# Will this change to a Trainium2 kernel pass its check?

The kernel runs 3 model parts in a row (siglip, confl, internlm) on the 8 cores of one Trainium2 chip. It is written with Tile and Bass and kept as a source tree under src/, which a build step joins into one file. The check builds it, runs it in the instruction-level simulator with the race detector on, and compares the outputs with a reference. The source before the change passes.

## The change

~~~diff
--- a/src/common/outputs.py
+++ b/src/common/outputs.py
@@ -4,10 +4,9 @@
         out = full[256 * h : 256 * h + 256, w * g : w * g + w].rearrange("(u r i) w -> r u i w", u=2, r=8)
         part = src[32 * g : 32 * g + 32, :].rearrange_multi_partition("(u i) w -> u i w", u=2)
         nc.gpsimd.remote_dma_broadcast_einops(out, part, remote_sem=sem, local_sem=s.sent, repeat="R u i w -> S R u i w")
-def send_blocks(nc, s, full, src, sem):
-    out = full.rearrange("(r i) (q w) -> r i q w", r=8, q=8)
+def send_blocks(nc, s, every, src, sem):
     part = src.rearrange_multi_partition("(q i) w -> q i w", q=8)
-    nc.gpsimd.remote_dma_broadcast_einops(out, part, remote_sem=sem, local_sem=s.sent, repeat="R q i w -> S R i q w")
+    nc.gpsimd.remote_dma_broadcast_einops(every, part, remote_sem=sem, local_sem=s.sent, repeat="R q i w -> S (R i) q w")
 def store(eng, out, full):
     view = lambda t: t.rearrange("(p r) c -> p (r c)", p=128)
     eng.dma_start(out=view(out), in_=view(full))
--- a/src/common/plan.py
+++ b/src/common/plan.py
@@ -23,6 +23,7 @@
                 ("recv0", [128, 2, 1152], BF), ("recv1", [128, 2, 1152], BF), ("hid0", [128, 5, 256], BF), ("hid1", [128, 5, 256], BF))
     yield chain(22528, 50176, ("h1", [128, 9, 512], BF), ("xnat", [128, 4, 1152], BF), ("xn1_0", [128, 1152], BF), ("xn1_1", [128, 1152], BF),
                 ("st1", [128, 4, 3, 6], F), ("mv1", [128, 4, 2], F), ("nx1", [128, 2, 2], F), ("nw1", [128, 2, 2, 2], F), ("x64", [64, 1152], BF))
+    yield chain(50176, 55296, ("y2all", [128, 8, 256], BF))
     yield chain(55296, 67776, ("qT", [128, 2, 512], BF), ("kT", [128, 2, 512], BF), ("V", [128, 4, 144], BF), ("P", [128, 3, 512], BF),
                 ("PT", [128, 2, 512], BF), ("mixT", [128, 2, 512], BF), ("sm", [128, 4, 4], F))
     yield chain(67776, 86272, ("cs", [128, 2, 4, 32], BF), ("cexp", [128, 8, 128], BF), ("cosT", [128, 512], BF), ("sinT", [128, 512], BF), ("swap", [128, 128], BF),
@@ -42,6 +43,6 @@
     yield chain(128480, 144864, ("iw_qkv", [128, 16, 512], BF))
     yield chain(175584, SLAB, ("kTc", [128, 128, 128], BF), ("ics", [128, 2, 64], BF))
     yield chain(55296, 67776, ("rowS", [1, 5632], BF))
-    yield chain(191968, 208352, ("rowT", [1, 1920], BF))
+    yield chain(191968, 208352, ("rowT", [1, 1920], BF), ("sg_qkv", [128, 3, 9, 144], BF))
     yield chain(86272, 94464, ("normS", [128, 2, 288], BF), ("normL", [128, 8, 256], BF))
 
--- a/src/schedule.py
+++ b/src/schedule.py
@@ -16,8 +16,8 @@
 ACT = mybir.ActivationFunctionType
 BF = mybir.dt.bfloat16
 TAIL = "junk hI it1 it2 rot vN snew qb qI sT im isum iP iPb idiag iPT hall1 ident ident32 ics iw_qkv kTc xown recv0 sel selg brow st mv tot nw tmp0 normO gsum y1_0 y1_1"
-LAST = "vN idiag iPT v0 v1 v2 v3 mixI iw_o part0 recv0 perm y1_1 sel y2"
-LATER = "y2 mixI y1_0 hI it1 it2 rot vN snew qb qI sT im isum iP iPb idiag iPT".split()
+LAST = "vN idiag iPT v0 v1 v2 v3 mixI iw_o part0 recv0 perm y1_1 sel y2 y2all"
+LATER = "y2 y2all mixI y1_0 hI it1 it2 rot vN snew qb qI sT im isum iP iPb idiag iPT".split()
 def prologue(nc, a, s, stream, ins, vs, vc, vt):
     splan.vectors(vs, ins)
     vectors.load(nc.scalar, vs, a["rowS"], s.vec_in)
@@ -163,7 +163,7 @@
         a.place(table)
     s, stream = Sems(tc), Stream(tc)
     vs, vc, vt = vectors.Vectors(), vectors.Columns(), vectors.Vectors()
-    full = [nc.dram_tensor(f"full{i}", list(o.shape), BF) for i, o in enumerate(outs)]
+    full = [nc.dram_tensor(f"full{i}", list(o.shape), BF) for i, o in enumerate(outs[0:2])]
     with tc.tile_critical(name="blocks", done={(s.fin, 1): a.listed(None, range(8), LATER) + [full[0][:, :]]}):
         prologue(nc, a, s, stream, ins, vs, vc, vt)
         later_loads(nc, a, s, stream, ins)
@@ -178,13 +178,13 @@
             nc.sync.wait_ge(sem, n)
         nc.sync.nop().then_inc(s.fin1, 1)
     outputs.store(nc.sync, outs[1], full[1])
-    with tc.tile_critical(name="last", done={(s.fin2, 1): a.listed(LAST, (0, 1, 2, 3, 5, 6)) + [full[2][:, :]]}):
+    with tc.tile_critical(name="last", done={(s.fin2, 1): a.listed(LAST, (0, 1, 2, 3, 5, 6))}):
         mix.values(nc, a, s, stream)
         mix.project(nc, a, s, stream)
         mix.collect(nc, a, s, 7)
-        outputs.send_blocks(nc, s, full[2], a["y2"][:, :], s.last)
+        outputs.send_blocks(nc, s, a["y2all"][:, :, :], a["y2"][:, :], s.last)
         nc.gpsimd.wait_ge(s.sent, 16 * (1 + 24 + 12 + 16 + 1 + 1))
         nc.gpsimd.wait_ge(s.last, 16)
         nc.gpsimd.nop().then_inc(s.fin2, 1)
-    outputs.store(nc.sync, outs[2], full[2])
+    nc.sync.dma_start(out=outs[2][:, :], in_=a["y2all"][:, :, :].rearrange("p q w -> p (q w)"))
 
--- a/src/siglip/layer.py
+++ b/src/siglip/layer.py
@@ -4,23 +4,23 @@
 from src.siglip.config import D, DH, EPS, FF, K, W
 ACT = mybir.ActivationFunctionType
 def start(nc, a, s, stream, rows, finish):
-    qkv.fold(nc, a, s, stream)
     for pair in range(2):
         for j in range(2):
             entry.statistics(nc, a, 2 * pair + j, stream.at(plan.X0 + 2 * pair + j))
         entry.normalize(nc, a, s, pair)
         if pair == 0:
-            qkv.scale(nc, a, s, 0)
+            qkv.scale(nc, a, s, stream, 0)
         for j in range(2):
             entry.turn(nc, a, s, 2 * pair + j)
             entry.keep(nc, a, s, 2 * pair + j)
         if pair == 0:
-            qkv.scale_k(nc, a, s)
+            qkv.scale_k(nc, a, s, stream)
             finish()
-            qkv.biases(nc, a, s, rows)
         else:
-            qkv.scale(nc, a, s, 2)
+            qkv.scale(nc, a, s, stream, 2)
         qkv.keys(nc, a, s, pair)
+    qkv.fold(nc, a, s, stream)
+    qkv.biases(nc, a, s, rows)
     qkv.keep(nc, a, s)
     qkv.values(nc, a, s)
     entry.residual(nc, a, s)
--- a/src/siglip/qkv.py
+++ b/src/siglip/qkv.py
@@ -5,7 +5,7 @@
 ACT = mybir.ActivationFunctionType
 BANKS = (4, 7, 5, 6)
 def fold(nc, a, s, stream):
-    t, w, ps, bias = nc.tensor, a["sw_qkv"], a.f32(4, 6), a["biasA"]
+    t, w, ps, bias = nc.tensor, a["sw_qkv"], a.f32(0, 6), a["biasA"]
     t.wait_ge(s.col_act, 1)
     for i in range(3):
         t.wait_ge(*stream.at(plan.WQ + i))
@@ -13,27 +13,25 @@
             out = ps[0:DH, 2 * i + hd : 2 * i + hd + 1]
             for c in range(K):
                 x = t.matmul(out, w[:, i, c, hd * DH : hd * DH + DH], bias[:, c : c + 1], start=c == 0, stop=c == K - 1, skip_group_check=True)
-        x.then_inc(s.fold_pe, 1)
-def scale(nc, a, s, i):
-    w = a["sw_qkv"][:, i, :, :]
+    x.then_inc(s.fold_pe, 1)
+def scale(nc, a, s, stream, i):
     nc.vector.wait_ge(s.col_act, 1)
-    nc.vector.wait_ge(s.fold_pe, i + 1)
-    nc.vector.tensor_tensor(w, w, a["gainA"][:, :].unsqueeze(2).broadcast_to([128, K, QKV]), ALU.mult).then_inc(s.fold_w, 1)
-def scale_k(nc, a, s):
-    nc.scalar.wait_ge(s.fold_pe, 2)
+    nc.vector.wait_ge(*stream.at(plan.WQ + i))
+    gain = a["gainA"][:, :].unsqueeze(2).broadcast_to([128, K, QKV])
+    nc.vector.tensor_tensor(a["sg_qkv"][:, i, :, :], a["sw_qkv"][:, i, :, :], gain, ALU.mult).then_inc(s.fold_w, 1)
+def scale_k(nc, a, s, stream):
+    nc.scalar.wait_ge(s.col_act, 1)
+    nc.scalar.wait_ge(*stream.at(plan.WK))
     for c in range(K):
-        w = a["sw_qkv"][:, 1, c, :]
-        x = nc.scalar.activation(w, w, ACT.Copy, scale=a["gainA"][:, c : c + 1])
+        x = nc.scalar.activation(a["sg_qkv"][:, 1, c, :], a["sw_qkv"][:, 1, c, :], ACT.Copy, scale=a["gainA"][:, c : c + 1])
     x.then_inc(s.fold_k, 1)
 def biases(nc, a, s, rows):
-    nc.vector.wait_ge(s.fold_pe, 3)
-    nc.vector.tensor_tensor(a["qkvb"][0:DH, :], a.f32(4, 6)[0:DH, :], rows[0:DH, 0:6], ALU.add).then_inc(s.fold_dve, 1)
+    nc.vector.wait_ge(s.fold_pe, 1)
+    nc.vector.tensor_tensor(a["qkvb"][0:DH, :], a.f32(0, 6)[0:DH, :], rows[0:DH, 0:6], ALU.add).then_inc(s.fold_dve, 1)
 def keys(nc, a, s, h):
-    t, h1, w = nc.tensor, a["h1"], a["sw_qkv"]
+    t, h1, w = nc.tensor, a["h1"], a["sg_qkv"]
     t.wait_ge(s.n1_act, 2 * h + 2)
     t.wait_ge(s.n1_evd, 2 * h + 2)
-    if not h:
-        t.wait_ge(s.fold_dve, 1)
     for g in range(4):
         i, hd = g // 2, g % 2
         t.wait_ge(*((s.fold_w, 1), (s.fold_k, 1))[i])
@@ -42,18 +40,21 @@
             x = t.matmul(ps, w[:, i, c, hd * DH : hd * DH + DH], h1[:, c, h * 256 : h * 256 + 256], start=c == 0, stop=c == K - 1, skip_group_check=True)
         x.then_inc(s.qk_pe, 1)
 def keep(nc, a, s):
+    nc.vector.wait_ge(s.fold_dve, 1)
     for g in range(4):
         i, hd = g // 2, g % 2
         ps, b = a.f32(BANKS[g])[0:DH, :], a["qkvb"][0:DH, g : g + 1]
         if i:
+            nc.scalar.wait_ge(s.fold_dve, 1)
             nc.scalar.wait_ge(s.qk_pe, 5 + g)
             nc.scalar.activation(a["kT"][0:DH, hd, :], ps, ACT.Identity, bias=b).then_inc(s.qk_act, 1)
         else:
             nc.vector.wait_ge(s.qk_pe, 5 + g)
             nc.vector.tensor_scalar(a["qT"][0:DH, hd, :], ps, b, SCALE, ALU.add, ALU.mult).then_inc(s.qk_dve, 1)
 def values(nc, a, s):
-    t, h1, w = nc.tensor, a["h1"], a["sw_qkv"]
+    t, h1, w = nc.tensor, a["h1"], a["sg_qkv"]
     t.wait_ge(s.fold_w, 2)
+    t.wait_ge(s.fold_dve, 1)
     for u in range(4):
         ps = a.f32(u, QKV)
         for c in range(K):
~~~

## Review

The diff adds sg_qkv behind rowT in the chain at byte 191968 and y2all at 50176, and moves qkv.fold behind both qkv.keys calls. Which tensors does plan.py place on those bytes, and how does chain lay out its members?

~~~text
$ cat -n src/common/plan.py | sed -n '1,60p'
1	from concourse import mybir
2	BF, F = mybir.dt.bfloat16, mybir.dt.float32
3	SLAB = 208896
4	def chain(o, end, *items):
5	    out = {}
6	    for name, shape, dtype in items:
7	        n = 4 if dtype == F else 2
8	        for s in shape[1:]:
9	            n *= s
10	        out[name] = (o, shape, dtype)
11	        o += -(-n // 32) * 32
12	    assert o <= end, (items[0][0], o, end)
13	    return out
14	def tables():
15	    yield chain(0, 2176, ("ident", [128, 128], BF), ("sel", [128, 2, 32], BF), ("gsum", [128, 128], F), ("selg", [4, 128], BF), ("perm", [128, 128], BF),
16	                ("fold", [128, 32], F), ("ident32", [128, 128], F), ("junk", [128, 8], F))
17	    yield chain(2176, 11072, ("biasA", [128, 9], BF), ("gainA", [128, 9], F), ("colC", [128, 96], BF), ("vecS", [128, 64], F), ("vecC", [128, 96], F), ("taps", [128, 15], F),
18	                ("brow", [4, 8, 288], BF), ("qkvb", [128, 6], F))
19	    yield chain(11072, 22528, ("xown", [128, 2, 288], F), ("xn0", [128, 288], BF), ("xn1", [128, 288], BF), ("tmp0", [128, 288], F), ("tmp1", [128, 288], F),
20	                ("normO", [128, 2, 256], BF), ("hsend0", [128, 288], BF), ("hsend1", [128, 288], BF), ("st", [128, 2, 6], F),
21	                ("mv", [128, 2, 2], F), ("tot", [128, 2, 4], F), ("nw", [128, 2, 2, 4], F), ("y0_0", [128, 288], BF), ("y0_1", [128, 288], BF), ("y1_0", [128, 256], BF), ("y1_1", [128, 256], BF), ("y2", [128, 256], BF))
22	    yield chain(22528, 55296, ("hall0", [128, 8, 288], BF), ("hall1", [128, 8, 288], BF), ("part0", [128, 2, 1152], BF), ("part1", [128, 2, 1152], BF),
23	                ("recv0", [128, 2, 1152], BF), ("recv1", [128, 2, 1152], BF), ("hid0", [128, 5, 256], BF), ("hid1", [128, 5, 256], BF))
24	    yield chain(22528, 50176, ("h1", [128, 9, 512], BF), ("xnat", [128, 4, 1152], BF), ("xn1_0", [128, 1152], BF), ("xn1_1", [128, 1152], BF),
25	                ("st1", [128, 4, 3, 6], F), ("mv1", [128, 4, 2], F), ("nx1", [128, 2, 2], F), ("nw1", [128, 2, 2, 2], F), ("x64", [64, 1152], BF))
26	    yield chain(55296, 67776, ("qT", [128, 2, 512], BF), ("kT", [128, 2, 512], BF), ("V", [128, 4, 144], BF), ("P", [128, 3, 512], BF),
27	                ("PT", [128, 2, 512], BF), ("mixT", [128, 2, 512], BF), ("sm", [128, 4, 4], F))
28	    yield chain(67776, 86272, ("cs", [128, 2, 4, 32], BF), ("cexp", [128, 8, 128], BF), ("cosT", [128, 512], BF), ("sinT", [128, 512], BF), ("swap", [128, 128], BF),
29	                ("diag", [128, 15, 128], BF), ("uT", [128, 526], BF), ("qraw", [128, 512], BF), ("kraw", [128, 512], BF), ("vraw", [128, 2, 256], BF), ("rt", [128, 2, 256], F),
30	                ("sig", [128, 2, 256], F), ("cst", [128, 4, 6], F), ("cmv", [128, 4, 2], F), ("csq", [128, 2, 4], F), ("ctot", [128, 2, 4], F), ("cstall", [128, 8, 8], F), ("cn", [128, 4, 128], BF))
31	    yield chain(67776, 86272, ("hI", [128, 8, 128], BF), ("it1", [128, 384], F), ("it2", [128, 384], F), ("rot", [128, 384], F), ("vN", [128, 128], BF),
32	                ("snew", [128, 2], F), ("qb", [128, 256], BF), ("qI", [128, 128, 2], BF), ("sT", [128, 256], F), ("im", [128, 4], F), ("isum", [128, 8], F),
33	                ("iP", [128, 2, 128], F), ("iPb", [128, 2, 128], BF), ("idiag", [128, 2, 128], BF), ("iPT", [128, 128, 2], BF), ("mixI", [128, 256], BF))
34	    yield chain(77536, 86272, ("rowL", [4, 10, 256], BF))
35	    yield chain(94880, 128480, ("sw_qkv", [128, 3, 9, 144], BF), ("sw_o", [72, 2, 1152], BF), ("sw_up", [128, 9, 538], BF), ("sw_down", [128, 5, 1152], BF))
36	    yield chain(94464, 102656, ("v0", [128, 32, 128], BF))
37	    yield chain(144864, 153056, ("v1", [128, 32, 128], BF))
38	    yield chain(102656, 110848, ("iw_o", [128, 2, 2048], BF))
39	    yield chain(112096, 128480, ("v2", [128, 32, 128], BF), ("v3", [128, 32, 128], BF))
40	    yield chain(128480, 175584, ("cw_f1up", [128, 8, 512], BF), ("cw_f1down", [128, 4, 1024], BF), ("cw_qkv", [128, 3, 8, 128], BF), ("cw_o", [128, 1, 1024], BF),
41	                ("cw_pw1", [128, 2, 8, 128], BF), ("cw_pw2", [128, 1, 1024], BF), ("cw_f2up", [128, 8, 512], BF), ("cw_f2down", [128, 4, 1024], BF))
42	    yield chain(128480, 144864, ("iw_qkv", [128, 16, 512], BF))
43	    yield chain(175584, SLAB, ("kTc", [128, 128, 128], BF), ("ics", [128, 2, 64], BF))
44	    yield chain(55296, 67776, ("rowS", [1, 5632], BF))
45	    yield chain(191968, 208352, ("rowT", [1, 1920], BF))
46	    yield chain(86272, 94464, ("normS", [128, 2, 288], BF), ("normL", [128, 8, 256], BF))
~~~

Lines 43 and 45 put kTc at 175584 and sg_qkv behind rowT: 191968 + 3840 = 195808, 7776 bytes long, inside kTc (32768 bytes). Lines 22-23 and the diff's new chain put y2all on hid0 and part of hid1. From the diff's schedule.py hunks: when are kTc and rowT filled, and what precedes start?

~~~text
$ cat -n src/schedule.py | sed -n '14,93p'
14	from src.siglip import layer as siglip
15	from src.siglip import plan as splan
16	ACT = mybir.ActivationFunctionType
17	BF = mybir.dt.bfloat16
18	TAIL = "junk hI it1 it2 rot vN snew qb qI sT im isum iP iPb idiag iPT hall1 ident ident32 ics iw_qkv kTc xown recv0 sel selg brow st mv tot nw tmp0 normO gsum y1_0 y1_1"
19	LAST = "vN idiag iPT v0 v1 v2 v3 mixI iw_o part0 recv0 perm y1_1 sel y2"
20	LATER = "y2 mixI y1_0 hI it1 it2 rot vN snew qb qI sT im isum iP iPb idiag iPT".split()
21	def prologue(nc, a, s, stream, ins, vs, vc, vt):
22	    splan.vectors(vs, ins)
23	    vectors.load(nc.scalar, vs, a["rowS"], s.vec_in)
24	    splan.load(nc, a, stream, ins)
25	    consts.make(nc, a, s)
26	    splan.load_rest(nc, a, stream, ins)
27	    pid = nc.sync.partition_id()
28	    cplan.load(nc, a, stream, ins, pid)
29	    cplan.vectors(vc, vt, ins, pid)
30	    iplan.vectors(vc, ins)
31	    vectors.load(nc.sync, vt, a["rowT"], s.vec_in3)
32	    vectors.load_columns(nc.sync, vc, a["colC"], s.vec_in2)
33	    iplan.keys(nc, a, stream, ins, 0)
34	    nc.tensor.wait_ge(s.con_dve, 1)
35	    ps, loaded = a.f32(7, vs.w), (s.vec_in, 16 * len(vs.loads))
36	    vectors.columns(nc, a, vs, a["rowS"], ps, loaded, s.vec_pe, slice(0, 18))
37	    nc.scalar.wait_ge(s.vec_pe, 1)
38	    nc.scalar.copy(a["biasA"][:, :], ps[:, 0:9])
39	    nc.scalar.copy(a["gainA"][:, :], ps[:, 9:18]).then_inc(s.col_act, 1)
40	    entry.residual_load(nc, a, s, ins, nc.gpsimd.partition_id())
41	    nc.tensor.wait_ge(s.col_act, 1)
42	    vectors.columns(nc, a, vs, a["rowS"], ps, loaded, s.vec_pe, slice(18, None))
43	def later_loads(nc, a, s, stream, ins):
44	    nc.sync.wait_ge(s.gat[1], 48)
45	    nc.sync.wait_ge(s.vec_pe, 3)
46	    iplan.keys(nc, a, stream, ins, 1)
47	    iplan.weights(nc, a, stream, ins)
48	    iplan.last(nc, a, stream, ins)
49	    nc.sync.wait_ge(s.dn_pe, 40)
50	    nc.sync.wait_ge(s.gat[1], 64)
51	    iplan.values(nc, a, stream, ins)
52	def blocks(nc, a, s, stream, vs, vc, vt, full):
53	    S, C = (lambda n: a["vecS"][:, vs.col[n] :]), (lambda n: a["vecC"][:, vc.col[n] :])
54	    C1 = lambda n: C(n)[:, 0:1]
55	    key = lambda c: keys.chunk(nc, a, s, stream, c, (4, 7))
56	    got = lambda h, k, row, factor: chain.collect(nc, a, s, h, k, cplan.ROW[row][1], factor, stream.at(cplan.ROW[row][0]))
57	    take = lambda h: chain.handover(nc, a, s, h, 1, 288, stream.at(splan.BD))
58	    go = lambda h, k, n: chain.settle(nc, a, s, h, k, n)
59	    out = lambda h, k: own.launch(nc, a, s, h, k, 256)
60	    def finish():
61	        vectors.keep(nc, a.f32(7, vs.w), a["vecS"][:, 0 : vs.w], (s.vec_pe, 2), s.vec_dve)
62	        for eng in (nc.scalar, nc.vector, nc.tensor):
63	            eng.wait_ge(s.vec_dve, 1)
64	    siglip.start(nc, a, s, stream, S("b_q"), finish)
65	    siglip.mixes(nc, a, s, stream)
66	    table(nc, a, ACT.Gelu_apprx_tanh, 0)
67	    sgo = lambda h: siglip.settle(nc, a, s, h)
68	    up_bias = a["vecS"][:, vs.col["b_up"] : vs.col["b_up"] + 4], S("b_up_t")
69	    siglip.up(nc, a, s, stream, 0, up_bias, {1: lambda: siglip.collect(nc, a, s, stream, 1), 2: lambda: sgo(1), 4: lambda: own.launch(nc, a, s, 1, 0, 288)})
70	    nc.tensor.wait_ge(s.at_x, 4)
71	    vectors.columns(nc, a, vt, a["rowT"], a.f32(4, 15), (s.vec_in3, 16), s.vec_pe)
72	    vectors.keep(nc, a.f32(4, 15), a["taps"][:, :], (s.vec_pe, 3), s.vec_dve)
73	    vectors.keep(nc, a["colC"][:, 0 : vc.w], a["vecC"][:, 0 : vc.w], (s.vec_in2, 16 * len(vc.loads)), s.vec_dve)
74	    for eng in (nc.scalar, nc.vector):
75	        eng.wait_ge(s.vec_dve, 3)
76	    tables.expand(nc, a, s, stream, a["taps"])
77	    siglip.down(nc, a, s, stream, 0, {})
78	    nc.tensor.wait_ge(s.vec_dve, 3)
79	    tables.norms(nc, a, s, stream)
80	    nc.vector.wait_ge(s.tab_act, 7)
81	    siglip.up(nc, a, s, stream, 1, up_bias, {2: lambda: take(0), 4: lambda: go(0, 1, 0)})
82	    siglip.down(nc, a, s, stream, 1, {1: lambda: out(0, 1)})
83	    table(nc, a, ACT.Silu, 1)
84	    nc.tensor.wait_ge(s.tab_act, 7)
85	    tables.turn(nc, a, s)
86	    up1 = lambda h, hooks: ff.up(nc, a, s, stream, h, "f1", 10 + 4 * h, 2, C("b_f1up"), cplan.F1UP, hooks)
87	    down1 = lambda h, hooks: ff.down(nc, a, s, stream, h, "f1", 10 + 4 * h, (24 + 4 * h, 18 + 4 * h, 6), cplan.F1DOWN, hooks)
88	    up1(0, {0: lambda: take(1), 1: lambda: go(1, 1, 0)})
89	    down1(0, {0: lambda: out(1, 1)})
90	    nc.tensor.wait_ge(s.tab_dve, 3)
91	    key(0)
92	    up1(1, {1: lambda: got(0, 2, "b_f1down", 0.5), 2: lambda: go(0, 2, 1), 3: lambda: out(0, 2)})
93	    down1(1, {})
~~~

Line 33 calls iplan.keys with 0 in the prologue on nc.sync, line 46 with 1 only after waits. Who else in src touches kTc, rowT or the fold semaphores?

~~~text
$ grep -rnE 'kTc|rowT|sw_qkv|def keys|fold_(w|k|pe|dve)|col_act|biasA|gainA|qkvb|WIDTH' src
src/schedule.py:18:TAIL = "junk hI it1 it2 rot vN snew qb qI sT im isum iP iPb idiag iPT hall1 ident ident32 ics iw_qkv kTc xown recv0 sel selg brow st mv tot nw tmp0 normO gsum y1_0 y1_1"
src/schedule.py:31:    vectors.load(nc.sync, vt, a["rowT"], s.vec_in3)
src/schedule.py:38:    nc.scalar.copy(a["biasA"][:, :], ps[:, 0:9])
src/schedule.py:39:    nc.scalar.copy(a["gainA"][:, :], ps[:, 9:18]).then_inc(s.col_act, 1)
src/schedule.py:41:    nc.tensor.wait_ge(s.col_act, 1)
src/schedule.py:71:    vectors.columns(nc, a, vt, a["rowT"], a.f32(4, 15), (s.vec_in3, 16), s.vec_pe)
src/internlm/plan.py:9:def keys(nc, a, stream, ins, part):
src/internlm/plan.py:12:        stream.load(nc.sync, KEYS + c, a["kTc"][:, KB * c : KB * c + KB, :], src[:, KB * c : KB * c + KB, :])
src/internlm/scores.py:12:        x = t.matmul(out[:, b, :], a["kTc"][:, b, :], a["qI"][:, b, :], start=b == 0, stop=b == B - 1, skip_group_check=True)
src/internlm/keys.py:11:            x = t.transpose(ps[:, b * 128 : b * 128 + 128], a["kTc"][:, GROUP * n + b, :], a["ident"][:, :])
src/internlm/keys.py:14:        nc.scalar.copy(a["kTc"][:, GROUP * n : GROUP * n + GROUP, :].rearrange("p b s -> p (b s)"), ps).then_inc(s.kt_act, 1)
src/common/plan.py:17:    yield chain(2176, 11072, ("biasA", [128, 9], BF), ("gainA", [128, 9], F), ("colC", [128, 96], BF), ("vecS", [128, 64], F), ("vecC", [128, 96], F), ("taps", [128, 15], F),
src/common/plan.py:18:                ("brow", [4, 8, 288], BF), ("qkvb", [128, 6], F))
src/common/plan.py:35:    yield chain(94880, 128480, ("sw_qkv", [128, 3, 9, 144], BF), ("sw_o", [72, 2, 1152], BF), ("sw_up", [128, 9, 538], BF), ("sw_down", [128, 5, 1152], BF))
src/common/plan.py:43:    yield chain(175584, SLAB, ("kTc", [128, 128, 128], BF), ("ics", [128, 2, 64], BF))
src/common/plan.py:45:    yield chain(191968, 208352, ("rowT", [1, 1920], BF))
src/common/sems.py:3:con_pool con_dve col_act fin fin1 fin2 res_in vec_in2 vec_in3 n1_dve n1_pe n1_evd n1_act qk_pe qk_dve qk_act v_pe v_act v_dve res_pe res_act
src/common/sems.py:6:sent kt_pe kt_act il_pe il_dve il_act il_sq fold_dve il_fold fold_pe fold_w fold_k hand_pe y_dve""".split()
src/siglip/layer.py:32:    bias = lambda hd: a["qkvb"][0:DH, 4 + hd : 5 + hd]
src/siglip/plan.py:19:        stream.load(nc.sync, WQ + i, a["sw_qkv"][:, i, :, :], rows(g(n), 9))
src/siglip/qkv.py:8:    t, w, ps, bias = nc.tensor, a["sw_qkv"], a.f32(4, 6), a["biasA"]
src/siglip/qkv.py:9:    t.wait_ge(s.col_act, 1)
src/siglip/qkv.py:16:        x.then_inc(s.fold_pe, 1)
src/siglip/qkv.py:18:    w = a["sw_qkv"][:, i, :, :]
src/siglip/qkv.py:19:    nc.vector.wait_ge(s.col_act, 1)
src/siglip/qkv.py:20:    nc.vector.wait_ge(s.fold_pe, i + 1)
src/siglip/qkv.py:21:    nc.vector.tensor_tensor(w, w, a["gainA"][:, :].unsqueeze(2).broadcast_to([128, K, QKV]), ALU.mult).then_inc(s.fold_w, 1)
src/siglip/qkv.py:23:    nc.scalar.wait_ge(s.fold_pe, 2)
src/siglip/qkv.py:25:        w = a["sw_qkv"][:, 1, c, :]
src/siglip/qkv.py:26:        x = nc.scalar.activation(w, w, ACT.Copy, scale=a["gainA"][:, c : c + 1])
src/siglip/qkv.py:27:    x.then_inc(s.fold_k, 1)
src/siglip/qkv.py:29:    nc.vector.wait_ge(s.fold_pe, 3)
src/siglip/qkv.py:30:    nc.vector.tensor_tensor(a["qkvb"][0:DH, :], a.f32(4, 6)[0:DH, :], rows[0:DH, 0:6], ALU.add).then_inc(s.fold_dve, 1)
src/siglip/qkv.py:31:def keys(nc, a, s, h):
src/siglip/qkv.py:32:    t, h1, w = nc.tensor, a["h1"], a["sw_qkv"]
src/siglip/qkv.py:36:        t.wait_ge(s.fold_dve, 1)
src/siglip/qkv.py:39:        t.wait_ge(*((s.fold_w, 1), (s.fold_k, 1))[i])
src/siglip/qkv.py:47:        ps, b = a.f32(BANKS[g])[0:DH, :], a["qkvb"][0:DH, g : g + 1]
src/siglip/qkv.py:55:    t, h1, w = nc.tensor, a["h1"], a["sw_qkv"]
src/siglip/qkv.py:56:    t.wait_ge(s.fold_w, 2)
~~~

The grep gave both loads to src/internlm/plan.py:9-12 and the other uses to keys.py:11 (read), keys.py:14 (write) and scores.py:12 (read); the split by part is not shown. Following those lines, which batches, hence bytes, does the prologue call fill?

~~~text
$ cat -n src/internlm/plan.py | sed -n '1,45p'
1	KEYS = 42
2	W = KEYS + 8
3	WO, ICOS, ISIN = range(W + 6, W + 9)
4	VALS = W + 9
5	KB, VB = 16, 32
6	def vectors(vec, ins):
7	    for t in range(2):
8	        vec.add(f"ilm_g{t}", ins["internlm_g_a"][1024 * t : 1024 * t + 1024], 8)
9	def keys(nc, a, stream, ins, part):
10	    src = ins["internlm_k_past"].rearrange("b k s e -> s (b k) e")
11	    for c in range(4 * part, 4 * part + 4):
12	        stream.load(nc.sync, KEYS + c, a["kTc"][:, KB * c : KB * c + KB, :], src[:, KB * c : KB * c + KB, :])
13	def values(nc, a, stream, ins):
14	    src = ins["internlm_v_past"].rearrange("b k s e -> s (b k) e")
15	    for c in range(4):
16	        stream.load(nc.sync, VALS + c, a[f"v{c}"][:, :, :], src[:, VB * c : VB * c + VB, :])
17	def weights(nc, a, stream, ins):
18	    lo, i = 0, W
19	    for n in ("w_q", "w_k", "w_v"):
20	        w = ins[f"internlm_{n}"]
21	        for t in range(2):
22	            out = a["iw_qkv"][:, 8 * t : 8 * t + 8, lo : lo + w.shape[1]]
23	            stream.load(nc.sync, i, out, w[1024 * t : 1024 * t + 1024, :].rearrange("(p c) n -> p c n", c=8))
24	            i += 1
25	        lo += w.shape[1]
26	def last(nc, a, stream, ins):
27	    stream.load(nc.sync, WO, a["iw_o"][:, :, :], ins["internlm_w_o"].rearrange("(g p) n -> p g n", p=128))
28	    for i, n in ((ICOS, "cos"), (ISIN, "sin")):
29	        stream.load(nc.sync, i, a["ics"][:, i - ICOS, :], ins[f"internlm_{n}"].broadcast_to([128, 64]))
~~~

The diff shows fold's new bank 0 write. From the diff's calls to entry.turn, entry.keep and qkv.values: which lines in src/siglip use a bank, or move n1_pe, n1_evd, n1_act, v_pe, qk_pe, dn_pe or vec_dve?

~~~text
$ grep -rnE 'a\.(f32|bf|bf16|bank|psum)|n1_|v_pe|v_act|v_dve|qk_|dn_pe|vec_dve|res_pe|vec_pe' src/siglip
src/siglip/layer.py:33:    for sem in (s.qk_dve, s.qk_act, s.v_act, s.v_dve):
src/siglip/layer.py:35:    nc.gpsimd.wait_ge(s.v_pe, 4)
src/siglip/qkv.py:8:    t, w, ps, bias = nc.tensor, a["sw_qkv"], a.f32(4, 6), a["biasA"]
src/siglip/qkv.py:30:    nc.vector.tensor_tensor(a["qkvb"][0:DH, :], a.f32(4, 6)[0:DH, :], rows[0:DH, 0:6], ALU.add).then_inc(s.fold_dve, 1)
src/siglip/qkv.py:33:    t.wait_ge(s.n1_act, 2 * h + 2)
src/siglip/qkv.py:34:    t.wait_ge(s.n1_evd, 2 * h + 2)
src/siglip/qkv.py:40:        ps = a.f32(BANKS[g])[0:DH, h * 256 : h * 256 + 256]
src/siglip/qkv.py:43:        x.then_inc(s.qk_pe, 1)
src/siglip/qkv.py:47:        ps, b = a.f32(BANKS[g])[0:DH, :], a["qkvb"][0:DH, g : g + 1]
src/siglip/qkv.py:49:            nc.scalar.wait_ge(s.qk_pe, 5 + g)
src/siglip/qkv.py:50:            nc.scalar.activation(a["kT"][0:DH, hd, :], ps, ACT.Identity, bias=b).then_inc(s.qk_act, 1)
src/siglip/qkv.py:52:            nc.vector.wait_ge(s.qk_pe, 5 + g)
src/siglip/qkv.py:53:            nc.vector.tensor_scalar(a["qT"][0:DH, hd, :], ps, b, SCALE, ALU.add, ALU.mult).then_inc(s.qk_dve, 1)
src/siglip/qkv.py:58:        ps = a.f32(u, QKV)
src/siglip/qkv.py:61:        x.then_inc(s.v_pe, 1)
src/siglip/qkv.py:62:        eng, sem = ((nc.scalar, s.v_act), (nc.vector, s.v_dve))[u % 2]
src/siglip/qkv.py:63:        eng.wait_ge(s.v_pe, u + 1)
src/siglip/entry.py:23:            v.wait_ge(s.n1_pe, 2 * j + 2)
src/siglip/entry.py:24:        v.tensor_scalar(a[f"xn1_{j}"][:, :], a["xnat"][:, t, :], mv[:, t, 0:1], r[:, j : j + 1], ALU.subtract, ALU.mult).then_inc(s.n1_dve, 1)
src/siglip/entry.py:26:    p, xn = nc.tensor, a[f"xn1_{t % 2}"][:, :].rearrange("r (p c) -> r c p", c=K)
src/siglip/entry.py:27:    p.wait_ge(s.n1_dve, t + 1)
src/siglip/entry.py:28:    for first, last, b, sem in ((0, CUT, 0, s.n1_act), (CUT, K, 2, s.n1_evd)):
src/siglip/entry.py:34:        i.then_inc(s.n1_pe, 1)
src/siglip/entry.py:38:    nc.scalar.wait_ge(s.n1_pe, 2 * t + 1)
src/siglip/entry.py:39:    nc.scalar.copy(out[:, 0:CUT, :], view(0, CUT)).then_inc(s.n1_act, 1)
src/siglip/entry.py:40:    nc.vector.wait_ge(s.n1_pe, 2 * t + 2)
src/siglip/entry.py:41:    nc.vector.tensor_copy(out[:, CUT:K, :], view(2, K - CUT)).then_inc(s.n1_evd, 1)
src/siglip/entry.py:47:    nc.tensor.wait_ge(s.qk_act, 2)
src/siglip/entry.py:49:        ps, r = a.f32(5 + h, W), slice(32 * h, 32 * h + 32)
src/siglip/entry.py:52:        i.then_inc(s.res_pe, 1)
src/siglip/entry.py:53:        nc.scalar.wait_ge(s.res_pe, h + 1)
~~~

KB = 16 and four chunks per part: part 0 ends at 175584 + 64*256 = 191968, so only part 1 covers sg_qkv; line 45 of schedule.py holds it behind vec_pe 3. For y2all, what runs before the last block?

~~~text
$ cat -n src/schedule.py | sed -n '94,173p'
94	    cqkv.project(nc, a, s, stream, 0, 3, (26, 6), C1, lambda: got(1, 2, "b_f1down", 0.5))
95	    go(1, 2, 1)
96	    out(1, 2)
97	    cqkv.rotate(nc, a, s, 0)
98	    cqkv.project(nc, a, s, stream, 1, 3, (26, 6), C1)
99	    table(nc, a, ACT.Exp, 2)
100	    cqkv.rotate(nc, a, s, 1)
101	    for h in range(2):
102	        outputs.send(nc, s, full[0], a[f"y0_{h}"][:, :], h, s.yout0)
103	    attn.run(nc, a, s, stream, 8, 4, (32, 26, 6), lambda h: got(h, 3, "b_o", 1.0), lambda h: go(h, 3, 2), lambda h: out(h, 3))
104	    table(nc, a, ACT.Sigmoid, 3)
105	    nc.tensor.wait_ge(s.dn_act, 30)
106	    nc.tensor.wait_ge(s.dn_dve, 10)
107	    key(1)
108	    conv.glu(nc, a, s, stream, 0, 4, C1)
109	    got(1, 3, "b_o", 1.0)
110	    go(1, 3, 2)
111	    out(1, 3)
112	    key(2)
113	    conv.glu(nc, a, s, stream, 1, 4, C1)
114	    table(nc, a, ACT.Silu, 4)
115	    nc.tensor.wait_ge(s.kt_act, 6)
116	    iqkv.fold(nc, a, s, stream, C("ilm_g0"), 0)
117	    conv.taps(nc, a, s)
118	    iqkv.fold(nc, a, s, stream, C("ilm_g1"), 1)
119	    for c in (3, 4):
120	        keys.chunk(nc, a, s, stream, c, (2, 3))
121	    conv.norm(nc, a, s, C1)
122	    nc.tensor.wait_ge(s.kt_act, 10)
123	    for j, h in enumerate((1, 0)):
124	        conv.project(nc, a, s, stream, h, (40 + 4 * j, 30 + 2 * j, 10 + 2 * j), {})
125	    nc.tensor.wait_ge(s.cv_dve, 4)
126	    key(5)
127	    got(1, 4, "b_pw2", 1.0)
128	    go(1, 4, 3)
129	    out(1, 4)
130	    for c in range(6, 8):
131	        key(c)
132	    up2 = lambda j, h, hooks: ff.up(nc, a, s, stream, h, "f2", 18 + 4 * j, 5, C("b_f2up"), cplan.F2UP, hooks)
133	    down2 = lambda j, h, hooks: ff.down(nc, a, s, stream, h, "f2", 18 + 4 * j, (48 + 4 * j, 34 + 4 * j, 14), cplan.F2DOWN, hooks)
134	    up2(0, 1, {0: lambda: got(0, 4, "b_pw2", 1.0), 1: lambda: go(0, 4, 3), 3: lambda: out(0, 4)})
135	    down2(0, 1, {})
136	    up2(1, 0, {3: lambda: got(1, 5, "b_f2down", 0.5)})
137	    def last_norm():
138	        own.average(nc, a, s, 1, 5)
139	        chain.final(nc, a, s, 1, 5)
140	        spread.square(nc, a, s)
141	    def last_spread():
142	        spread.average(nc, a, s, 11)
143	        spread.normalize(nc, a, s)
144	    down2(1, 0, {0: last_norm, 2: last_spread, "last": lambda: spread.launch(nc, a, s)})
145	    nc.gpsimd.wait_ge(s.gat[1], 96)
146	def tail(nc, a, s, stream, full):
147	    got = lambda: chain.collect(nc, a, s, 0, 5, cplan.ROW["b_f2down"][1], 0.5, stream.at(cplan.B_F2))
148	    outputs.send(nc, s, full[1], a["y1_1"][:, :], 1, s.yout1)
149	    iqkv.project(nc, a, s, 6, got)
150	    table(nc, a, ACT.Exp, 5)
151	    own.average(nc, a, s, 0, 5)
152	    iqkv.rotate(nc, a, s, stream)
153	    chain.final(nc, a, s, 0, 5)
154	    nc.gpsimd.wait_ge(s.y_dve, 4)
155	    outputs.send(nc, s, full[1], a["y1_0"][:, :], 0, s.yout1)
156	    scores.cached(nc, a, s)
157	    scores.softmax(nc, a, s)
158	def run(tc, ins, outs):
159	    nc = tc.nc
160	    ins = {n: t[(slice(None),) * len(t.shape)] for n, t in ins.items()}
161	    a = Arena(nc, plan.SLAB)
162	    for table in plan.tables():
163	        a.place(table)
164	    s, stream = Sems(tc), Stream(tc)
165	    vs, vc, vt = vectors.Vectors(), vectors.Columns(), vectors.Vectors()
166	    full = [nc.dram_tensor(f"full{i}", list(o.shape), BF) for i, o in enumerate(outs)]
167	    with tc.tile_critical(name="blocks", done={(s.fin, 1): a.listed(None, range(8), LATER) + [full[0][:, :]]}):
168	        prologue(nc, a, s, stream, ins, vs, vc, vt)
169	        later_loads(nc, a, s, stream, ins)
170	        blocks(nc, a, s, stream, vs, vc, vt, full)
171	        for sem, n in ((s.gat[1], 96), (s.y_dve, 3), (s.yout0, 16 * 8), (s.il_dve, 1), (s.dn_act, 42), (s.dn_dve, 14), (s.up_act, 26), *(stream.at(iplan.ISIN + c) for c in range(5))):
172	            nc.sync.wait_ge(sem, n)
173	        nc.sync.nop().then_inc(s.fin, 1)
~~~

The entry.py lines show turn's banks 0 and 2 read before n1_act and n1_evd, which keys waits for. From send_blocks and stream.at in the diff: which lines define or use broadcast_einops, hid, the at and load methods, and waits on gat, last and sent?

~~~text
$ grep -rnE 'broadcast_einops|hid|def (at|load|listed|place|send_blocks|launch|collect|columns|keep)|s\.(last|sent|gat|fin1)\b|y2|vec_pe|WK' src
src/schedule.py:19:LAST = "vN idiag iPT v0 v1 v2 v3 mixI iw_o part0 recv0 perm y1_1 sel y2"
src/schedule.py:20:LATER = "y2 mixI y1_0 hI it1 it2 rot vN snew qb qI sT im isum iP iPb idiag iPT".split()
src/schedule.py:36:    vectors.columns(nc, a, vs, a["rowS"], ps, loaded, s.vec_pe, slice(0, 18))
src/schedule.py:37:    nc.scalar.wait_ge(s.vec_pe, 1)
src/schedule.py:42:    vectors.columns(nc, a, vs, a["rowS"], ps, loaded, s.vec_pe, slice(18, None))
src/schedule.py:44:    nc.sync.wait_ge(s.gat[1], 48)
src/schedule.py:45:    nc.sync.wait_ge(s.vec_pe, 3)
src/schedule.py:50:    nc.sync.wait_ge(s.gat[1], 64)
src/schedule.py:61:        vectors.keep(nc, a.f32(7, vs.w), a["vecS"][:, 0 : vs.w], (s.vec_pe, 2), s.vec_dve)
src/schedule.py:71:    vectors.columns(nc, a, vt, a["rowT"], a.f32(4, 15), (s.vec_in3, 16), s.vec_pe)
src/schedule.py:72:    vectors.keep(nc, a.f32(4, 15), a["taps"][:, :], (s.vec_pe, 3), s.vec_dve)
src/schedule.py:145:    nc.gpsimd.wait_ge(s.gat[1], 96)
src/schedule.py:171:        for sem, n in ((s.gat[1], 96), (s.y_dve, 3), (s.yout0, 16 * 8), (s.il_dve, 1), (s.dn_act, 42), (s.dn_dve, 14), (s.up_act, 26), *(stream.at(iplan.ISIN + c) for c in range(5))):
src/schedule.py:175:    with tc.tile_critical(name="tail", done={(s.fin1, 1): a.listed(TAIL, (0, 1, 2, 3, 4, 5)) + [full[1][:, :]]}):
src/schedule.py:179:        nc.sync.nop().then_inc(s.fin1, 1)
src/schedule.py:185:        outputs.send_blocks(nc, s, full[2], a["y2"][:, :], s.last)
src/schedule.py:186:        nc.gpsimd.wait_ge(s.sent, 16 * (1 + 24 + 12 + 16 + 1 + 1))
src/schedule.py:187:        nc.gpsimd.wait_ge(s.last, 16)
src/internlm/mix.py:34:def collect(nc, a, s, arrived):
src/internlm/mix.py:43:    nc.vector.tensor_copy(a["y2"][:, :], ps).then_inc(s.il_dve, 1)
src/internlm/spread.py:27:def launch(nc, a, s):
src/internlm/spread.py:29:    exchange.gather(nc, s, a["hall1"][:, :, 0:256], a["hsend1"][:, 0:256], s.gat[1])
src/internlm/qkv.py:18:    v.wait_ge(s.gat[1], ARRIVE * arrived)
src/internlm/qkv.py:19:    nc.scalar.wait_ge(s.gat[1], ARRIVE * arrived)
src/common/outputs.py:6:        nc.gpsimd.remote_dma_broadcast_einops(out, part, remote_sem=sem, local_sem=s.sent, repeat="R u i w -> S R u i w")
src/common/outputs.py:7:def send_blocks(nc, s, full, src, sem):
src/common/outputs.py:10:    nc.gpsimd.remote_dma_broadcast_einops(out, part, remote_sem=sem, local_sem=s.sent, repeat="R q i w -> S R i q w")
src/common/arena.py:13:    def place(self, table):
src/common/arena.py:19:    def listed(self, names, banks, without=()):
src/common/stream.py:5:    def at(self, i):
src/common/stream.py:7:    def load(self, eng, i, out, in_):
src/common/mlp.py:6:    t, hall, hid = nc.tensor, a[f"hall{h}"], a[f"hid{h}"]
src/common/mlp.py:7:    t.wait_ge(s.gat[h], ARRIVE * arrived)
src/common/mlp.py:17:        nc.scalar.activation(hid[0:rows, m, :], ps[0:rows, :], func, bias=bias(m)[0:rows, 0:1]).then_inc(s.up_act, 1)
src/common/plan.py:21:                ("mv", [128, 2, 2], F), ("tot", [128, 2, 4], F), ("nw", [128, 2, 2, 4], F), ("y0_0", [128, 288], BF), ("y0_1", [128, 288], BF), ("y1_0", [128, 256], BF), ("y1_1", [128, 256], BF), ("y2", [128, 256], BF))
src/common/plan.py:23:                ("recv0", [128, 2, 1152], BF), ("recv1", [128, 2, 1152], BF), ("hid0", [128, 5, 256], BF), ("hid1", [128, 5, 256], BF))
src/common/vectors.py:21:def load_columns(eng, vec, tile, sem):
src/common/vectors.py:24:def load(eng, vec, row, sem):
src/common/vectors.py:27:def columns(nc, a, vec, row, ps, loaded, sem, part=slice(None)):
src/common/vectors.py:35:def keep(nc, ps, out, ready, sem):
(63 lines in all)
~~~

The diff's schedule.py hunk at line 178 shows send_blocks filling y2all in the block after the tail; the sender side is still to be read. First, from stream.at(plan.WQ + i) and plan.WK in the diff: what are these indices, and which queue loads them?

~~~text
$ cat -n src/siglip/plan.py | sed -n '1,45p'
1	from src.siglip.config import DH
2	X0, X1, X2, X3, WQ, WK, WV, WO, UP, DOWN, DOWN_T, BO, BD, GM, BM = range(15)
3	def vectors(vec, ins):
4	    g = lambda n: ins[f"siglip_{n}"]
5	    for n in ("b_a", "g_a"):
6	        vec.add(n, g(n), 9)
7	    for n in ("b_q", "b_k", "b_v"):
8	        vec.add(n, g(n), 1, 2)
9	    vec.add("b_up", g("b_up")[0:512], 4)
10	    vec.add("b_up_t", g("b_up")[512:538])
11	def rows(w, k):
12	    return w.rearrange("(p c) n -> p c n", c=k)
13	def load(nc, a, stream, ins):
14	    g = lambda n: ins[f"siglip_{n}"]
15	    x = g("x").rearrange("(t p) n -> p t n", p=128)
16	    for t in range(4):
17	        stream.load(nc.sync, X0 + t, a["xnat"][:, t, :], x[:, t, :])
18	    for i, n in enumerate(("w_q", "w_k", "w_v")):
19	        stream.load(nc.sync, WQ + i, a["sw_qkv"][:, i, :, :], rows(g(n), 9))
20	def load_rest(nc, a, stream, ins):
21	    g = lambda n: ins[f"siglip_{n}"]
22	    put = lambda i, out, in_: stream.load(nc.sync, i, out, in_)
23	    put(WO, a["sw_o"][:, :, :], g("w_o").rearrange("(h p) n -> p h n", p=DH))
24	    put(UP, a["sw_up"][:, :, :], rows(g("w_up"), 9))
25	    put(DOWN, a["sw_down"][:, 0:4, :], rows(g("w_down")[0:512, :], 4))
26	    put(DOWN_T, a["sw_down"][0:26, 4, :], g("w_down")[512:538, :])
27	    for i, n in ((BO, "b_o"), (BD, "b_down"), (GM, "g_m"), (BM, "b_m")):
28	        put(i, a["brow"][:, i - BO, :], g(n).rearrange("(g w) -> g w", g=4))
~~~

The schedule.py lines call vectors.columns and vectors.keep on bank 7 first and, for vec_pe 3, on bank 4. In src/common/vectors.py, where does columns increment its semaphore, and does keep order the bank reads ahead of keys?

~~~text
$ cat -n src/common/vectors.py | sed -n '1,45p'
1	class Vectors:
2	    def __init__(self):
3	        self.n, self.w, self.col, self.loads, self.cuts = 0, 0, {}, [], []
4	    def add(self, name, ap, k=1, blocks=1):
5	        n = ap.shape[0]
6	        self.col[name] = self.w
7	        self.loads.append((self.n, n, ap))
8	        for b in range(blocks):
9	            m = n // blocks
10	            for c in range(k):
11	                self.cuts.append((self.w, self.n + b * m + c, m // k, k))
12	                self.w += 1
13	        self.n += n
14	class Columns:
15	    def __init__(self):
16	        self.w, self.col, self.loads = 0, {}, []
17	    def add(self, name, ap, k=1):
18	        self.col[name] = self.w
19	        self.loads.append((self.w, k, ap))
20	        self.w += k
21	def load_columns(eng, vec, tile, sem):
22	    for lo, k, ap in vec.loads:
23	        eng.dma_start(out=tile[:, lo : lo + k], in_=ap.rearrange("(p k) -> p k", k=k)).then_inc(sem, 16)
24	def load(eng, vec, row, sem):
25	    for lo, n, ap in vec.loads:
26	        eng.dma_start(out=row[:, lo : lo + n], in_=ap.rearrange("(r n) -> r n", r=1)).then_inc(sem, 16)
27	def columns(nc, a, vec, row, ps, loaded, sem, part=slice(None)):
28	    t, one = nc.tensor, a["ident"][0:1, 0:1]
29	    if not part.start:
30	        t.matmul(ps, a["ident"][:, :], a["sel"][:, 0, 16:17].broadcast_to([128, vec.w]), start=True, stop=True, skip_group_check=True)
31	    t.wait_ge(*loaded)
32	    for w, lo, n, k in vec.cuts[part]:
33	        x = t.matmul(ps[0:n, w : w + 1], row[:, lo : lo + (n - 1) * k + 1 : k], one, start=True, stop=True, skip_group_check=True)
34	    x.then_inc(sem, 1)
35	def keep(nc, ps, out, ready, sem):
36	    nc.vector.wait_ge(*ready)
37	    nc.vector.tensor_copy(out, ps).then_inc(sem, 1)
38	def spread(nc, a, banks, rows, out, loaded, pe, act):
39	    t, n, W = nc.tensor, rows.shape[1], rows.shape[2]
40	    per = 512 // W
41	    for load in loaded:
42	        t.wait_ge(*load)
43	    for j in range(0, n, per):
44	        ps, k = a.f32(banks[j // per]), min(per, n - j)
45	        if j // per > 1:
~~~

The LATER edit depends on listed in src/common/arena.py:19, found by the last grep. Does it list every named tile but those in without, and does it treat a new overlapping name such as y2all like y2?

~~~text
$ cat -n src/common/arena.py | sed -n '1,40p'
1	import math
2	from concourse import mybir
3	BF16, F32 = mybir.dt.bfloat16, mybir.dt.float32
4	SIZE = {BF16: 2, F32: 4}
5	BANKS = 8
6	class Arena:
7	    def __init__(self, nc, nbytes):
8	        self.nc = nc
9	        slab = nc.alloc_sbuf_tensor("arena", [128, nbytes], mybir.dt.uint8)
10	        self.base, self.nbytes = nc.lookup_mloc(slab).addr, nbytes
11	        self.t = {}
12	        self.bank = [nc.alloc_psum_tensor(f"bank{i}", [128, 512], F32) for i in range(BANKS)]
13	    def place(self, table):
14	        for name, (offset, shape, dtype) in table.items():
15	            need = math.prod(shape[1:]) * SIZE[dtype]
16	            assert offset % 32 == 0 and offset + need <= self.nbytes, (name, offset, need)
17	            assert name not in self.t, name
18	            self.t[name] = self.nc.alloc_sbuf_tensor_at(name, shape, dtype, offset=self.base + offset)
19	    def listed(self, names, banks, without=()):
20	        names = [n for n in self.t if n not in without] if names is None else names.split()
21	        return [self.t[n][(slice(None),) * len(self.t[n].shape)] for n in names] + [self.bank[b][:, :] for b in banks]
22	    def __getitem__(self, name):
23	        return self.t[name]
24	    def f32(self, i, n=512):
25	        return self.bank[i][:, 0:n]
26	    def b16(self, i, n=1024):
27	        return self.bank[i][:, :].bitcast(BF16)[:, 0:n]
~~~

Arena lines 19-21 show plain name listing; vectors.py:34-37 shows the increment of columns and the wait and copy of keep, src/siglip/plan.py:2 the load indices. From send_blocks in the diff: which library lines define the einops broadcast and limit its destination, partitions or pattern when the target lies in SBUF?

~~~text
$ grep -rnE 'def (_?remote_dma|rearrange_multi_partition|.*einops)|(assert|raise|if) .*([Mm]ulti_?partition|remote|broadcast|repeat|SBUF|n_part|num_part).*(dma|remote|repeat|dst|out)' lib/concourse/bass.py
(library or docs, not printed)
~~~

The grep points to lib/concourse/bass.py:811, the definition of the einops broadcast; it showed no limit itself. From line 811 on, how are a grouped partition (R i) and a multi-partition source treated when the destination is SBUF?

~~~text
$ cat -n lib/concourse/bass.py | sed -n '800,879p'
(library or docs, not printed)
~~~

bass.py:811-846 passes both access patterns through a conversion to multi-partition views and forwards the call to the Rust side, so those lines did not show how a grouped (R i) is treated for SBUF. src/internlm/mix.py, which orders the remote write, was not opened; both points stay open. The other hazards close on read lines. Does the changed kernel pass the check?

## Verdict

1. The change writes gained weights to sg_qkv, leaves sw_qkv raw, runs fold after both keys calls in bank 0, and sends y2 into SBUF y2all.
2. Memory of sg_qkv: rowT ends at 191968 + 3840 = 195808, where sg_qkv starts, inside kTc. Prologue chunks 0-3 end at 175584 + 64*256 = 191968. Chunks 4-7 wait for vec_pe 3 (schedule.py:45); columns reaches that at line 71, on the tensor engine behind values. Closed.
3. Bank 0: the second keys call waits for n1_act 4, the copy of the last turn (entry.py:39), before fold. values waits for fold_dve, so biases has read it. Closed.
4. Bank 7: keys no longer waits for fold_dve, but finish makes the tensor engine wait for vec_dve 1 (schedule.py:61-63) after keep's read (vectors.py:35-37). Closed.
5. Counts: fold_pe is now 1 and biases waits for 1; keep waits for fold_dve on both engines. No wait precedes its own source: of the fold semaphores keys needs only fold_w and fold_k, whose writers no longer need fold. Closed.
6. y2all covers hid0 and part of hid1 (50176 to 54272). Locally schedule.py:171 waits for dn_act and dn_dve. A peer's write likely follows every core's contribution through collect in mix.py, which was not opened: open, the heaviest risk.
7. The (R i) pattern into SBUF has the old layout by index; its Rust handling is unread: open, likely harmless.

Forecast: passes.

## The check

~~~text
tile_stack_siglip_confl_internlm.py: 37 modules, 1342 lines
Relative error of output 0 in the simulator: 3.627e-03
Relative error of output 1 in the simulator: 4.877e-03
Relative error of output 2 in the simulator: 6.306e-03
1 passed
~~~

## What the pass rests on

The verdict was right: the check printed 1 passed, with relative error 6.306e-03 on output 2. The diff puts fold and biases behind both keys calls, and keep now waits for qkvb by itself. What does the check report once the scalar engine loses that wait?

In keep of src/siglip/qkv.py the scalar engine reads qkvb as the bias of kT. The vector engine writes qkvb in biases, which now waits for fold, and fold stands behind both keys calls on the tensor engine. The scalar engine's other waits there, qk_pe 7 and 8, are met by the second keys call, before fold. Without the wait for fold_dve, nothing read so far orders the write of qkvb before the scalar read, so that read can find qkvb unwritten.

~~~diff
--- a/src/siglip/qkv.py
+++ b/src/siglip/qkv.py
@@ -45,7 +45,6 @@
         i, hd = g // 2, g % 2
         ps, b = a.f32(BANKS[g])[0:DH, :], a["qkvb"][0:DH, g : g + 1]
         if i:
-            nc.scalar.wait_ge(s.fold_dve, 1)
             nc.scalar.wait_ge(s.qk_pe, 5 + g)
             nc.scalar.activation(a["kT"][0:DH, hd, :], ps, ACT.Identity, bias=b).then_inc(s.qk_act, 1)
         else:
~~~

The build should succeed; the run should fail on qkvb between the scalar activation in keep and the vector tensor_tensor in biases, likely as an uninitialized read, otherwise as a RaceCondition.

~~~text
tile_stack_siglip_confl_internlm.py: 37 modules, 1341 lines
E   concourse.bass_interp.WorkerFailure: Worker process crashed during simulation: 1 (exit code 1), 2 (exit code 1), 3 (exit code 1), 4 (exit code 1), 5 (exit code 1), 6 (exit code 1), 7 (exit code 1), 8 (exit code 1)
E   Worker 1 raised RuntimeError: Attempt to read data for sbuf tensor timed_kernel/qkvb_109 (id: 22) accessed memory that's uninitialized [len(self.mem_ids) = 124]
E   caused by RuntimeError: in instruction I-709: OpDebugInfo(OpDebugInfoData { op_name: None, tensorizer_id: None, filename: Some("tile_stack_siglip_confl_internlm.py"), lineno: Some(1049), bass_funcname: Some("siglip_qkv__keep"), kernel_name: Some("test_tile_stack_siglip_confl_internlm:timed_kernel"), 
E   (The other workers' errors are in this exception's `raised`, and on stderr.)
1 failed
~~~

## Why

The changed kernel runs fold behind both keys calls, so the qk_pe counts no longer imply that biases has written qkvb; keep therefore waits for fold_dve on the vector and scalar engines. With the scalar wait removed, all eight workers crashed, and worker 1 reported an uninitialized read of qkvb in keep; the changed kernel had passed. That run isolates the scalar wait alone. The runs do not isolate the vec_pe 3 wait ahead of the kTc load over sg_qkv, the bank 0 waits, or the placement of y2all over hid0 and part of hid1.

In these runs and in the source before, the scalar read of qkvb in keep held where a fold_dve wait preceded it, on the scalar engine or on the tensor engine ahead of the qk_pe increments, and failed where neither did.

Read before the verdict: src/common/plan.py:1-60, src/schedule.py:14-93, src/internlm/plan.py:1-45, src/schedule.py:94-173, src/siglip/plan.py:1-45, src/common/vectors.py:1-45, src/common/arena.py:1-40, lib/concourse/bass.py:800-879.
